# Will this change to a Trainium2 kernel pass its check?

The kernel runs 3 model parts in a row (pythia, gemma, granited) on the 8 cores of one Trainium2 chip. It is written with Tile and Bass and kept as a source tree under src/, which a build step joins into one file. The check builds it, runs it in the instruction-level simulator with the race detector on, and compares the outputs with a reference. The source before the change passes.

## The change

~~~diff
--- a/src/granited/layer.py
+++ b/src/granited/layer.py
@@ -12,7 +12,6 @@
     def gather(self, name, src, key=None, pattern=GATHER, **sizes):
         window = next(w for w, spec in WINDOWS.items() if name in spec.buffers)
         getattr(self, window).gather(self.t[name][:], src, pattern, key, **sizes)
-        self.w.signal(self.nc.gpsimd)
         return self.t[name]
     def gather_rows(self, name, src, key):
         return self.gather(name, src, key, "R (i m) f -> S (R i) m f", m=CORES)
@@ -28,7 +27,7 @@
         self.w.until((0, "gu2"))
         self.tables = Tables(self)
     def build_early(self):
-        self.w.until((0, "d3"))
+        self.w.until((0, "d0"))
 def pick_rows(L, by_column, scale, out):
     junk = L.small("junk", [128, 32], F32)
     L.nc.vector.scalar_tensor_tensor(
--- a/src/granited/loads.py
+++ b/src/granited/loads.py
@@ -3,7 +3,7 @@
 from src.common.weights import stacked
 from src.granited.config import LAYERS
 from src.granited.plan import PAGES, pages
-PACE = {(0, "k0"): 8, (0, "q1"): 5}
+PACE = {(0, "k0"): 8, (0, "d1"): 6, (1, "d2"): 5}
 def layer_loads(ins, l):
     k = ins["k_past"][l].rearrange("(i b) o (h s) e -> (b h) i (o s e)", i=2, h=8)
     v = ins["v_past"][l].rearrange("(w c) o (h s) e -> (c h) w (o s e)", c=2, h=64)
--- a/src/granited/stage_decoder.py
+++ b/src/granited/stage_decoder.py
@@ -11,15 +11,15 @@
 LN_EXP, TANH = "natural_log_exp_and_others", "exp_and_others"
 INPUT = (
     "D00 D01 X00 rope D02 D03 X01 D04 D05 X02 D06 D07 X03 keys0 keys1 keys2 keys3 O D10 S0 D11 N0 F0 "
-    "D12 D13 D14 D15 D16 r0a begin first signal after L3 X10 X11 X12"
+    "D12 D13 D14 D15 D16 r0a begin first signal after L6 X10 X11 X12"
 )
 ORDERS = (
     "kv q score Y0 r0b open0 L1 soft D17 X13 turn mix r0c L2 tanh D20 D21 X20 D30 D31 X30 D22 input out "
-    "r0d L3 S1 D23 X21 N1 F1 D32 D33 X31 gate_up silu r0e L6 D24 D25 D34 D35 D26 down X22 X32 ahead send "
+    "r0d L3 S1 D23 X21 N1 F1 D32 D33 X31 gate_up silu r0e D24 D25 D34 D35 D26 down signal after L6 X22 X32 ahead send "
     "D27 D36 D37 X23 X33 next0 next1 next2 next3",
     "r1a open1 L8 kv q score r1b L4 soft w4 turn mix r1c tanh S2 w2 Y1 N2 w8 out r1d L1 S3 w2 N3 w6 gate_up behind F2 silu "
     "r1e L6 w16 down ahead send E open2 next0 next1 next2 next3",
-    "r2a kv behind F3 q score r2b soft w4 turn mix tanh w16 r2c out Y2 w10 r2d gate_up silu w10 r2e after Y3 down",
+    "r2a kv behind F3 q score r2b soft w4 turn mix tanh w16 r2c out Y2 w10 r2d gate_up silu sent w10 r2e after Y3 down",
 )
 def begin(L, y):
     L.tables.take_x(y)
@@ -50,6 +50,7 @@
         run_script(order, {
             **stages, **beside, "L": lambda n: L.w.burst(n), "after": lambda: L.w.burst(0, L.w.given),
             "behind": lambda: behind_arrival(L), "signal": lambda: L.w.signal(L.nc.tensor),
+            "sent": lambda: L.w.signal(L.nc.gpsimd),
             "w": lambda *digits: L.consts.warm_up(L.bank("warming"), int("".join(map(str, digits)))),
             "begin": lambda: begin(L, before.y), "open": lambda n: open_window(L, n, before),
             "keys": lambda n: prep_keys(L, l, n), "next": lambda n: prep_keys(L, l + 1, n),
~~~

## Review

The change moves signals, waits and load pacing. The question here is where signal, until, burst, given and PACE are defined and used in src.

~~~text
$ grep -rnE 'signal|\.until\(|burst|given|PACE|behind' src
src/pythia/stage_attention.py:29:    L.stream.follow("pythia", late_loads(L)).until("late")
src/gemma/layer.py:27:        self.loads.until("gains")
src/gemma/stage_attention.py:46:    L.loads.until("gate_up0")
src/gemma/stage_up.py:61:    section = L.loads.until("gate_up1")
src/gemma/stage_up.py:63:    L.loads.until("gate_up2")
src/gemma/stage_up.py:64:    L.loads.until("w_down3")
src/common/stream.py:3:from src.common.order import behind
src/common/stream.py:5:PACED = 8
src/common/stream.py:30:        behind(self.tc, section, inst.ins, why)
src/common/stream.py:38:            self.paced = self.paced or self.stream.take(PACED)
src/common/stream.py:57:        self.tiles, self.bursts = {}, 0
src/common/stream.py:58:        self.signals, self.given = None, 0
src/common/stream.py:59:    def issue(self, name, loads, signals=0):
src/common/stream.py:61:            if signals:
src/common/stream.py:62:                self.stream.nc.sync.wait_ge(self.signals, signals)
src/common/stream.py:72:    def burst(self, n, signals=0):
src/common/stream.py:73:        self.bursts += 1
src/common/stream.py:74:        self.issue(f"burst{self.bursts}", [next(self.loads) for _ in range(n)], signals)
src/common/stream.py:75:    def signal(self, engine):
src/common/stream.py:76:        self.signals = self.signals or self.stream.tc.alloc_semaphore(f"{self.owner}_signals")
src/common/stream.py:77:        engine.nop().then_inc(self.signals, 1)
src/common/stream.py:78:        self.given += 1
src/common/order.py:18:def behind(tc, later, earlier, why):
src/common/order.py:25:        behind(tc, nop.ins, ins, "wait here, not at the exit")
src/common/columns.py:45:        columns.window.behind_arrival(columns.output.store(where, self.every, by_all))
src/common/columns.py:73:            columns.window.behind_arrival(first)
src/common/exchange.py:86:    def behind_arrival(self, reader):
src/common/exchange.py:87:        for signal in self.cc.barrier_signals:
src/common/exchange.py:88:            no_dep(self.exchange.tc, reader.ins, signal, "the arrival comes after the entry barrier")
src/granited/layer.py:15:        self.w.signal(self.nc.gpsimd)
src/granited/layer.py:28:        self.w.until((0, "gu2"))
src/granited/layer.py:31:        self.w.until((0, "d3"))
src/granited/loads.py:6:PACE = {(0, "k0"): 8, (0, "q1"): 5}
src/granited/loads.py:36:            pace = PACE.get((l, key)) or pace
src/granited/stage_decoder.py:3:from src.common.order import behind, run_script, see_all
src/granited/stage_decoder.py:14:    "D12 D13 D14 D15 D16 r0a begin first signal after L3 X10 X11 X12"
src/granited/stage_decoder.py:20:    "r1a open1 L8 kv q score r1b L4 soft w4 turn mix r1c tanh S2 w2 Y1 N2 w8 out r1d L1 S3 w2 N3 w6 gate_up behind F2 silu "
src/granited/stage_decoder.py:22:    "r2a kv behind F3 q score r2b soft w4 turn mix tanh w16 r2c out Y2 w10 r2d gate_up silu w10 r2e after Y3 down",
src/granited/stage_decoder.py:27:def behind_arrival(L):
src/granited/stage_decoder.py:28:    behind(L.tc, L.nc.gpsimd.nop().ins, L.arrived.ins, "leave the DMA engines to the gather")
(42 lines in all)
~~~

The grep placed signal, burst and issue in src/common/stream.py lines 57 to 78, and PACE in src/granited/loads.py line 6. How does the stream issue, pace and wait?

~~~text
$ cat -n src/common/stream.py | sed -n '1,80p'
1	from collections import deque
2	from contextlib import contextmanager
3	from src.common.order import behind
4	LANES = 16
5	PACED = 8
6	class Load:
7	    def __init__(self, key, tiles, moves, pace=0):
8	        self.key, self.moves, self.pace = key, moves, pace
9	        self.tiles = tiles if isinstance(tiles, list) else [tiles]
10	class Stream:
11	    def __init__(self, tc):
12	        self.tc, self.nc = tc, tc.nc
13	        self.ring = deque(tc.alloc_semaphore(f"lane{n}") for n in range(LANES))
14	        self.seen = []
15	    def take(self, n):
16	        lanes = [self.ring[i] for i in range(n)]
17	        self.ring.rotate(-n)
18	        return lanes
19	    @contextmanager
20	    def section(self, name):
21	        done = {}
22	        with self.tc.tile_critical(name=name, done=done) as section:
23	            yield Section(self, done, section)
24	        self.seen.append(section)
25	    def follow(self, owner, loads):
26	        return LoadList(self, owner, loads)
27	    def load(self, queue, out, in_):
28	        self.seen.append(queue.dma_start(out=out, in_=in_).ins)
29	    def hold_section(self, section, inst, why):
30	        behind(self.tc, section, inst.ins, why)
31	class Section:
32	    def __init__(self, stream, done, critical):
33	        self.stream, self.done, self.critical = stream, done, critical
34	        self.count, self.paced, self.turn = {}, None, 0
35	    def issue(self, load):
36	        sp, last = self.stream.nc.sync, {}
37	        if load.pace:
38	            self.paced = self.paced or self.stream.take(PACED)
39	        else:
40	            (lane,) = self.stream.take(1)
41	            if lane in self.count:
42	                sp.wait_ge(lane, self.count[lane])
43	        for out, in_ in load.moves:
44	            if load.pace:
45	                lane = self.paced[self.turn % load.pace]
46	                self.turn += 1
47	            if load.pace and lane in self.count:
48	                sp.wait_ge(lane, self.count[lane])
49	            sp.dma_start(out=out, in_=in_).then_inc(lane, 16)
50	            self.count[lane] = last[lane] = self.count.get(lane, 0) + 16
51	        for lane, count in last.items():
52	            self.done.setdefault((lane, count), []).extend(load.tiles)
53	        return last
54	class LoadList:
55	    def __init__(self, stream, owner, loads):
56	        self.stream, self.owner, self.loads = stream, owner, iter(loads)
57	        self.tiles, self.bursts = {}, 0
58	        self.signals, self.given = None, 0
59	    def issue(self, name, loads, signals=0):
60	        with self.stream.section(f"{self.owner}_{name}") as section:
61	            if signals:
62	                self.stream.nc.sync.wait_ge(self.signals, signals)
63	            for load in loads:
64	                section.issue(load)
65	        self.tiles.update((load.key, load.tiles[0]) for load in loads)
66	        return section.critical
67	    def until(self, key):
68	        loads = []
69	        while not loads or loads[-1].key != key:
70	            loads.append(next(self.loads))
71	        return self.issue(key if isinstance(key, str) else "_".join(map(str, key)), loads)
72	    def burst(self, n, signals=0):
73	        self.bursts += 1
74	        self.issue(f"burst{self.bursts}", [next(self.loads) for _ in range(n)], signals)
75	    def signal(self, engine):
76	        self.signals = self.signals or self.stream.tc.alloc_semaphore(f"{self.owner}_signals")
77	        engine.nop().then_inc(self.signals, 1)
78	        self.given += 1
79	    def __getitem__(self, key):
80	        return self.tiles[key]
~~~

LoadList.signal adds 1 to self.signals and counts given at lines 75 to 78 of src/common/stream.py. Which loads does the granited list hold, in what order, and into which tiles?

~~~text
$ cat -n src/granited/loads.py | sed -n '1,70p'
1	from src.common.names import BF16, P
2	from src.common.stream import Load
3	from src.common.weights import stacked
4	from src.granited.config import LAYERS
5	from src.granited.plan import PAGES, pages
6	PACE = {(0, "k0"): 8, (0, "q1"): 5}
7	def layer_loads(ins, l):
8	    k = ins["k_past"][l].rearrange("(i b) o (h s) e -> (b h) i (o s e)", i=2, h=8)
9	    v = ins["v_past"][l].rearrange("(w c) o (h s) e -> (c h) w (o s e)", c=2, h=64)
10	    o = stacked(ins["w_o"][l])
11	    rows = {n: ins[n][l].rearrange("(q m) n -> q (m n)", q=128) for n in ("w_k", "w_v", "w_q", "w_gate", "w_up", "w_down")}
12	    one = lambda src: ((2048,), [((slice(None),), src)])
13	    two = lambda a, b: ((2, a.shape[1]), [((0,), a), ((1,), b)])
14	    slots = lambda src: ((8, 256), [((s,), src[:, s]) for s in (slice(0, 4), slice(4, 8))])
15	    cut = lambda n, width=2048: slice(width * n, width * (n + 1))
16	    loads = {"kv": two(rows["w_k"], rows["w_v"])}
17	    loads.update((f"k{n}", one(k[:, n])) for n in range(2))
18	    loads.update((f"q{n}", one(rows["w_q"][:, cut(n)])) for n in range(2))
19	    loads.update((f"d{n}", one(rows["w_down"][:, cut(n)])) for n in range(4))
20	    loads.update((f"gu{n}", two(*(rows[w][:, cut(n)] for w in ("w_gate", "w_up")))) for n in range(4))
21	    for key, src in (("v", v), ("o", o)):
22	        loads.update((f"{key}{n}", slots(src[:, cut(n, 8)])) for n in range(2))
23	    return loads
24	def short_runs(moves):
25	    for out, in_ in moves:
26	        if len(out.shape) > 2:
27	            yield out, in_
28	            continue
29	        out, in_ = (ap.rearrange("p (x y c) -> p y x c", y=2, c=256) for ap in (out, in_))
30	        yield from ((out[:, y], in_[:, y]) for y in range(2))
31	def all_loads(L):
32	    loads = [layer_loads(L.ins, l) for l in range(LAYERS)]
33	    pace = None
34	    for stage in PAGES:
35	        for l, key, _ in pages(stage):
36	            pace = PACE.get((l, key)) or pace
37	            shape, moves = loads[l][key]
38	            t = L.place(f"{key}_{l}", [P, *shape], BF16)
39	            moves = [(t[(slice(None), *where)], src) for where, src in moves]
40	            yield Load((l, key), t, moves if stage == "g_up" else list(short_runs(moves)), pace)
~~~

The diff showed burst and signal used in src/granited/stage_decoder.py. What does each token of the order scripts do there?

~~~text
$ cat -n src/granited/stage_decoder.py | sed -n '1,80p'
1	from src.common.handover import Output
2	from src.common.names import BF16
3	from src.common.order import behind, run_script, see_all
4	from src.common.pe import copy_in_turn, transposes
5	from src.gemma import stage_down as down
6	from src.granited.attend import mix, scores, softmax, turn
7	from src.granited.config import B, LAYERS
8	from src.granited.mlp import down_proj, gate_up, gather_hid, out_proj
9	from src.granited.project import alloc_keys, prep_keys, project_kv, project_q
10	from src.granited.residual import Residual, first_x
11	LN_EXP, TANH = "natural_log_exp_and_others", "exp_and_others"
12	INPUT = (
13	    "D00 D01 X00 rope D02 D03 X01 D04 D05 X02 D06 D07 X03 keys0 keys1 keys2 keys3 O D10 S0 D11 N0 F0 "
14	    "D12 D13 D14 D15 D16 r0a begin first signal after L3 X10 X11 X12"
15	)
16	ORDERS = (
17	    "kv q score Y0 r0b open0 L1 soft D17 X13 turn mix r0c L2 tanh D20 D21 X20 D30 D31 X30 D22 input out "
18	    "r0d L3 S1 D23 X21 N1 F1 D32 D33 X31 gate_up silu r0e L6 D24 D25 D34 D35 D26 down X22 X32 ahead send "
19	    "D27 D36 D37 X23 X33 next0 next1 next2 next3",
20	    "r1a open1 L8 kv q score r1b L4 soft w4 turn mix r1c tanh S2 w2 Y1 N2 w8 out r1d L1 S3 w2 N3 w6 gate_up behind F2 silu "
21	    "r1e L6 w16 down ahead send E open2 next0 next1 next2 next3",
22	    "r2a kv behind F3 q score r2b soft w4 turn mix tanh w16 r2c out Y2 w10 r2d gate_up silu w10 r2e after Y3 down",
23	)
24	def begin(L, y):
25	    L.tables.take_x(y)
26	    L.residual = Residual(L)
27	def behind_arrival(L):
28	    behind(L.tc, L.nc.gpsimd.nop().ins, L.arrived.ins, "leave the DMA engines to the gather")
29	def open_window(L, n, before):
30	    if n == 0:
31	        L.open_window("gathers0", *down.place_others(before))
32	        before.end[2] = before.end[3] = L.gathers0
33	    elif n == 1:
34	        L.open_window("gathers1")
35	    else:
36	        L.open_window("gathers2", down.place_last(before))
37	        before.end[4] = L.gathers2
38	def out(L, l):
39	    L.x = L.residual.send(f"xm{l}", out_proj(L, l))[:]
40	def send(L, l):
41	    L.x = L.residual.send(f"xa{l + 1}", L.y)[:]
42	def ahead(L):
43	    alloc_keys(L)
44	    L.nc.scalar.preload_act_table_set(LN_EXP)
45	def run(L, before, beside):
46	    L.nc.scalar.preload_act_table_set(LN_EXP)
47	    alloc_keys(L)
48	    for l, order in enumerate((INPUT + " " + ORDERS[0], *ORDERS[1:])):
49	        stages = {f"r{l}{part}": (lambda stage: lambda: L.arena.enter(stage))(f"r{l}{part}") for part in "abcde"}
50	        run_script(order, {
51	            **stages, **beside, "L": lambda n: L.w.burst(n), "after": lambda: L.w.burst(0, L.w.given),
52	            "behind": lambda: behind_arrival(L), "signal": lambda: L.w.signal(L.nc.tensor),
53	            "w": lambda *digits: L.consts.warm_up(L.bank("warming"), int("".join(map(str, digits)))),
54	            "begin": lambda: begin(L, before.y), "open": lambda n: open_window(L, n, before),
55	            "keys": lambda n: prep_keys(L, l, n), "next": lambda n: prep_keys(L, l + 1, n),
56	            "rope": lambda: L.tables.rope(L.psum()), "first": lambda: first_x(L),
57	            "kv": lambda: project_kv(L, l), "q": lambda: project_q(L, l), "score": lambda: scores(L, l),
58	            "soft": lambda: softmax(L, l), "turn": lambda: turn(L, l), "mix": lambda: mix(L, l),
59	            "tanh": lambda: L.nc.scalar.preload_act_table_set(TANH), "input": lambda: L.residual.load(L.tables.x_own),
60	            "out": lambda: out(L, l), "gate_up": lambda: gate_up(L, l), "silu": lambda: gather_hid(L, l), "ahead": lambda: ahead(L),
61	            "down": lambda: down_proj(L, l), "send": lambda: send(L, l),
62	        }, nc=L.nc)
63	    see_all(L.tc, L.nc.sync, [*L.stream.seen, *L.exchange.seen])
64	    finish(L, L.residual.last(L.y))
65	def finish(L, res):
66	    nc = L.nc
67	    o = L.small("osb", [B, 128, 2], BF16)
68	    for t in range(2):
69	        ps = L.ring("products", [B, 128], BF16)
70	        transposes(nc, [(ps[:], res[:, 32 * t : 32 * t + 32])], L.ident[:])
71	        copy_in_turn(nc, t + 1)(o[:, :, t], ps[:])
72	    y = Output(L, L.gather("last", o[:].rearrange("b q t -> b (q t)"), "o"))
73	    y.store(slice(None), y.tile[:].rearrange("b r n -> b (r n)"), by_all=True, queue=nc.scalar)
74	    L.exchange.settle()
~~~

The first grep showed self.w.signal and self.w.until in src/granited/layer.py lines 15, 28 and 31. What do gather, load_early and build_early do there?

~~~text
$ cat -n src/granited/layer.py | sed -n '1,60p'
1	from src.common.exchange import GATHER
2	from src.common.names import ALU, CORES, F32, P
3	from src.common.program import Layer
4	from src.granited.loads import all_loads
5	from src.granited.plan import WINDOWS
6	from src.granited.tables import Tables
7	class Granited(Layer):
8	    def __init__(self, program):
9	        super().__init__(program, "granited", WINDOWS)
10	    def psum(self):
11	        return self.ring("products", [P, 512], F32)
12	    def gather(self, name, src, key=None, pattern=GATHER, **sizes):
13	        window = next(w for w, spec in WINDOWS.items() if name in spec.buffers)
14	        getattr(self, window).gather(self.t[name][:], src, pattern, key, **sizes)
15	        self.w.signal(self.nc.gpsimd)
16	        return self.t[name]
17	    def gather_rows(self, name, src, key):
18	        return self.gather(name, src, key, "R (i m) f -> S (R i) m f", m=CORES)
19	    def source(self, tag, shape, dtype, align=32):
20	        self.exchange.settle_key(tag)
21	        return self.small(tag, shape, dtype, align=align)
22	    def weight(self, l, tag, slot):
23	        tile, n = self.w[l, f"{tag}{slot // 8}"], slot % 8
24	        return tile[:, n] if tag in ("v", "o") else tile[:, 256 * n : 256 * (n + 1)]
25	    def load_early(self):
26	        self.program.rank_on("gpsimd")
27	        self.w = self.stream.follow("granited", all_loads(self))
28	        self.w.until((0, "gu2"))
29	        self.tables = Tables(self)
30	    def build_early(self):
31	        self.w.until((0, "d3"))
32	def pick_rows(L, by_column, scale, out):
33	    junk = L.small("junk", [128, 32], F32)
34	    L.nc.vector.scalar_tensor_tensor(
35	        junk[:], by_column, scale, L.tables.stack32, op0=ALU.mult, op1=ALU.mult, accum_out=out
36	    )
~~~

Those files showed that the change removes the gpsimd signal of each gather, stops build_early at d0, and rewrites the scripts. Where does src/granited/plan.py define PAGES, pages and WINDOWS?

~~~text
$ grep -rnE . src/granited/plan.py
1:from src.common.arena import area, banks
2:from src.common.exchange import Spec
3:from src.common.names import CORES, P
4:from src.granited.config import B
5:AREAS = {
6:    "gathered0": area(77.5, 5, "r0b", "r1a"),
7:    "gathered1": area(12, 5, "r1a", "r2a"),
8:    "gathered2": area(114.75, 8, "r1e", "r2e"),
9:    "table32": area(151.5, 0.75, "g_up", "r2e"),
10:    "consts": area(72, 5, "g_up", "r2e"),
11:    "kt": area(135.5, 8.25, "g_down", "r2a"),
12:    "small": area(31.5, 9, "r0a", "r2e"),
13:    "products": banks(4, 4, "g_up", "r2e"),
14:    "keys": banks(4, 4, "g_down", "r2e"),
15:    "warming": banks(0, 1, "r1a", "r2e"),
16:}
17:PAGES = {
18:    "g_up": {0: "k0 58.5 k1 54 kv 63 q0 67.5 v0 147.5 v1 20.5 o0 161.5 o1 165.5 gu0 174.5 gu1 182.5 gu2 190.5"},
19:    "g_down": {0: "q1 77.5 gu3 87 d0 95 d1 99 d2 127.5 d3 131.5", 1: "k0 40.5 k1 44.5 kv 48.5"},
20:    "r0b": {1: "q0 54"},
21:    "r0c": {1: "q1 147.5 v0 20.5"},
22:    "r0d": {1: "v1 161.5 o0 165.5 o1 0"},
23:    "r0e": {1: "gu0 4 gu1 174.5 gu2 182.5 gu3 190.5 d0 87 d1 91"},
24:    "r1a": {1: "d2 95 d3 99", 2: "k0 127.5 k1 131.5 kv 40.5 q0 44.5 q1 104.5 v0 108.5"},
25:    "r1b": {2: "v1 48.5 o0 54 o1 147.5 gu0 152.5"},
26:    "r1d": {2: "gu1 161.5"},
27:    "r1e": {2: "gu2 174.5 gu3 182.5 d0 77.5 d1 20.5 d2 0 d3 4"},
28:}
29:LAST_USE = {"kv": "a", "q": "a", "v": "b", "o": "c", "gu": "d", "d": "e"}
30:def pages(stage):
31:    for l, words in PAGES[stage].items():
32:        words = words.split()
33:        yield from ((l, key, float(at)) for key, at in zip(words[::2], words[1::2]))
34:for stage in PAGES:
35:    for l, key, at in pages(stage):
36:        tag = key.rstrip("0123456789")
37:        last = (f"r{l - 1}e" if l else "g_down") if tag == "k" else f"r{l}{LAST_USE[tag]}"
38:        AREAS[f"{key}_{l}"] = area(at, 8 if tag == "gu" else 4, stage, last)
39:WINDOWS = {}
40:for n, names in enumerate(("mix0 xm0 hid0 xa1", "mix1 xm1 hid1 xa2", "mix2 xm2 hid2")):
(44 lines in all)
~~~

Pages of plan.py give list order: q1 gu3 d0 d1 d2 d3 of layer 0 and k0 k1 kv of layer 1 in g_down, so L6 after the first signal takes d1, d2, d3, k0, k1, kv. How does src/common/arena.py place tiles?

~~~text
$ cat -n src/common/arena.py | sed -n '1,80p'
1	from itertools import combinations
2	from typing import NamedTuple
3	import concourse.bass as bass
4	from src.common.names import F32, P, size_of
5	KB = 1024
6	SBUF_BYTES = 831 * 256
7	BANK = 2048
8	PSUM_BYTES = 8 * BANK
9	DMA_ALIGN = 256
10	class Area(NamedTuple):
11	    start: int
12	    size: int
13	    first: str
14	    last: str
15	    banks: bool = False
16	    def meets(self, other):
17	        return self.start < other.start + other.size and other.start < self.start + self.size
18	def area(start_kb, size_kb, first, last=None):
19	    return Area(int(start_kb * KB), int(size_kb * KB), first, last or first)
20	def banks(start, count, first, last=None):
21	    return Area(start * BANK, count * BANK, first, last or first, banks=True)
22	class Arena:
23	    def __init__(self, tc, stages, plans):
24	        self.tc, self.order = tc, {stage: n for n, stage in enumerate(stages)}
25	        self.areas = {(owner, name): a for owner, plan in plans.items() for name, a in plan.items()}
26	        self.now, self.stage = 0, stages[0]
27	        self.check()
28	    def check(self):
29	        for who, a in self.areas.items():
30	            assert a.start + a.size <= (PSUM_BYTES if a.banks else SBUF_BYTES), f"area {who} ends too high"
31	        sbuf = {who: a for who, a in self.areas.items() if not a.banks}
32	        for (x, a), (y, b) in combinations(sbuf.items(), 2):
33	            together = self.order[a.first] <= self.order[b.last] and self.order[b.first] <= self.order[a.last]
34	            assert not (together and a.meets(b)), (
35	                f"areas {x} and {y} are live together and share bytes; free then: "
36	                + str(self.free(max(a.first, b.first, key=self.order.get)))
37	            )
38	    def free(self, stage):
39	        n, at, gaps = self.order[stage], 0, []
40	        live = [a for a in self.areas.values() if not a.banks and self.order[a.first] <= n <= self.order[a.last]]
41	        for a in sorted(live) + [Area(SBUF_BYTES, 0, stage, stage)]:
42	            if a.start > at:
43	                gaps.append((at / KB, (a.start - at) / KB))
44	            at = max(at, a.start + a.size)
45	        return gaps
46	    def __enter__(self):
47	        self._sb = self.tc.tile_pool(name="arena", bufs=1)
48	        self._ps = self.tc.tile_pool(name="banks", bufs=1, space=bass.MemoryType.PSUM)
49	        self.sb, self.ps = self._sb.__enter__(), self._ps.__enter__()
50	        return self
51	    def __exit__(self, *args):
52	        self._ps.__exit__(*args)
53	        self._sb.__exit__(*args)
54	    def enter(self, stage):
55	        assert self.order[stage] >= self.now, stage
56	        self.now, self.stage = self.order[stage], stage
57	    def tile(self, owner, name, shape, dtype, at, bufs):
58	        a = self.areas[owner, name]
59	        assert self.order[a.first] <= self.now <= self.order[a.last], f"{owner}'s area {name} is not live"
60	        slot = -(-size_of(shape, dtype) // BANK) * BANK if a.banks else size_of(shape, dtype)
61	        assert at + bufs * slot <= a.size, f"{owner}'s area {name} is too small"
62	        place = f"{owner}_{name}_{at}"
63	        pool = self.ps if a.banks else self.sb
64	        return pool.tile(list(shape), dtype, name=place, tag=place, bufs=bufs, offset=a.start + at)
65	class Places:
66	    def __init__(self, arena, owner):
67	        self.arena, self.owner, self.shelves = arena, owner, {}
68	    def place(self, area, shape, dtype, at=0, bufs=1):
69	        assert at % 32 == 0, (area, at)
70	        return self.arena.tile(self.owner, area, shape, dtype, at, bufs)
71	    def bank(self, area, shape=(P, 512), dtype=F32, n=0):
72	        return self.arena.tile(self.owner, area, shape, dtype, n * BANK, 1)
73	    def ring(self, area, shape, dtype=F32):
74	        return self.arena.tile(self.owner, area, shape, dtype, 0, self.arena.areas[self.owner, area].size // BANK)
75	    def shelf(self, area):
76	        if area not in self.shelves:
77	            self.shelves[area] = Shelf(self, area)
78	        return self.shelves[area]
79	class Shelf:
80	    def __init__(self, places, area):
~~~

The arena refuses shared bytes only for SBUF areas live together. The call in src/common/stream.py line 22 is tc.tile_critical with a done table. What do the docs say on the order of the scheduler?

~~~text
$ grep -rnE 'tile_critical|alloc_semaphore|program order|priority' docs
(library or docs, not printed)
~~~

Which scheduler mode does the source set, and where?

~~~text
$ grep -rnE 'Tile[A-Z]|tile\.|schedule|in_order|issue_after|keep_order' src
src/main.py:8:from src.schedule import SHARED, STAGES, run
src/main.py:14:    with Program(tc, ins, outs, STAGES, PLANS) as program, tc.manual_schedule():
~~~

src/main.py line 14 sets tc.manual_schedule. src/granited/layer.py takes GATHER from src/common/exchange.py. On which engine do gathers run and which semaphores do they use?

~~~text
$ cat -n src/common/exchange.py | sed -n '1,80p'
1	from typing import NamedTuple
2	import concourse.bass as bass
3	from concourse.libnrt import PhysicalAddress, get_dma_mask_from_physical, logical_to_physical_core_id
4	from src.common.names import CORES, ENG, GROUP
5	from src.common.order import no_dep
6	GATHER = "R p f -> S p R f"
7	SCATTER = "R p S f -> S p R f"
8	RING = 72
9	IN_FLIGHT = 6
10	DMA_ENGINES = 16
11	class Spec(NamedTuple):
12	    buffers: dict
13	    arrivals: int
14	    counted: bool = False
15	    @property
16	    def slots(self):
17	        return self.arrivals + (IN_FLIGHT if self.counted else 0)
18	class Exchange:
19	    def __init__(self, tc):
20	        self.tc, self.nc = tc, tc.nc
21	        self.sent = []
22	        self.seen = []
23	        self.windows = 0
24	    def open(self, name, buffers, slots, counted=False):
25	        self.windows += 1
26	        return Window(self, name, buffers, slots, counted)
27	    def settle(self, left=0):
28	        while len(self.sent) > left:
29	            self.wait_sent(0)
30	    def settle_key(self, key):
31	        for i in reversed(range(len(self.sent))):
32	            if self.sent[i][4] == key:
33	                self.wait_sent(i)
34	    def wait_sent(self, i):
35	        window, slot, n, source, _ = self.sent.pop(i)
36	        window.cc.wait_inc(slot, n, acquire_for_writing=[source], block_collective=True)
37	        window.free_sent.append(slot)
38	class Window:
39	    def __init__(self, exchange, name, buffers, slots, counted):
40	        self.exchange, self.counted = exchange, counted
41	        every = [b[:] for b in buffers]
42	        sems = RING if exchange.windows == 1 else slots
43	        with exchange.tc.collective(replica_groups=GROUP, sems=sems, shared_outs=every, stream=name) as cc:
44	            cc.wait_entry_barrier(synchronizes=every)
45	        self.cc, self.free, self.free_sent = cc, list(cc.sems)[-slots:], []
46	    def slot(self):
47	        return self.free.pop(0)
48	    def sent_slot(self):
49	        if not self.counted:
50	            return None
51	        self.exchange.settle(IN_FLIGHT - 1)
52	        return self.free_sent.pop() if self.free_sent else self.slot()
53	    def gather(self, out, in_, pattern, key=None, **sizes):
54	        self._broadcast("repeat", out, in_, pattern, key, sizes)
55	    def scatter(self, out, in_, pattern, key=None, **sizes):
56	        self._broadcast("rearrange", out, in_, pattern, key, sizes)
57	    def _broadcast(self, form, out, in_, pattern, key, sizes):
58	        sent, recv = self.sent_slot(), self.slot()
59	        inc = self.cc.remote_dma_broadcast_einops(
60	            out, in_, remote_sem=recv, local_sem=sent, sizes=sizes or None, **{form: pattern}
61	        )
62	        self.exchange.seen.append(self.cc.wait_inc(recv, inc, acquire=[out]).ins)
63	        if self.counted:
64	            n = self.exchange.nc.gpsimd.remote_dma_broadcast_local_sem_inc
65	            self.exchange.sent.append((self, sent, n, in_, key))
66	        else:
67	            self.exchange.seen.append(self.cc.last_trigger.ins)
68	    def send(self, moves_of, engines, out, source, arrivals, key=None):
69	        sent, recv = self.sent_slot(), self.slot()
70	        ends = set()
71	        for arm in self.exchange.tc.SwitchCoreId([ENG.Pool], n=128):
72	            rank = arm.logical % CORES
73	            moves = moves_of(rank)
74	            self.cc.remote_dma_fused(transfers_to(arm, moves, recv.sem, engines), local_sem=sent)
75	            ends.add(len(moves) * engines)
76	            if arrivals(rank):
77	                self.cc.wait_inc(recv, arrivals(rank), acquire=[out])
78	        (end,) = ends
79	        self.exchange.sent.append((self, sent, end, source, key))
80	    def to_pair(self, halves, mine):
~~~

Gathers go through src/common/exchange.py lines 57 to 67. The imports of src/granited/stage_decoder.py name src/granited/mlp.py for down_proj, gate_up, gather_hid and out_proj. What tensor-engine work and which weights stand in them?

~~~text
$ cat -n src/granited/mlp.py | sed -n '1,60p'
1	from src.common.arena import DMA_ALIGN
2	from src.common.names import ACTF, ALU, BF16, F32
3	from src.common.norms import half_inverse_root_dve
4	from src.common.pe import accumulate, grouped
5	from src.granited.config import B, D, EPS
6	from src.granited.layer import pick_rows
7	from src.granited.residual import sum_squares, take
8	def out_proj(L, l):
9	    y, mix = L.psum(), L.mix
10	    for t in range(2):
11	        accumulate(L.nc, y[:, 32 * t : 32 * t + 32], [
12	            (L.weight(l, "o", j)[:, t::2], mix[:, j // 2, 32 * (j % 2) : 32 * (j % 2) + 32]) for j in range(16)
13	        ])
14	    return y[:, 0:64]
15	def gate_up(L, l):
16	    nc = L.nc
17	    take(L, L.x.rearrange("p m (t b) -> p (m t) b", b=B), 1, l)
18	    gu = L.gu = L.psum()
19	    st = L.small("stm", [128, 8], F32)
20	    columns = lambda i, j: L.w[l, f"gu{i // 4}"][:, :, 512 * (i % 4) + 128 * j : 512 * (i % 4) + 128 * j + 128]
21	    for i in grouped(nc, gu[:, 0:256], 16, lambda i, j: (L.xg[:, i], columns(i, j))):
22	        if i == 0:
23	            L.arrived = nc.tensor.nop()
24	        if i == 6:
25	            pick_rows(L, sum_squares(L), 1.0 / D, st[:, 0:1])
26	            L.rh, L.rr = half_inverse_root_dve(nc, st, EPS)
27	def gather_hid(L, l):
28	    nc, gu = L.nc, L.gu
29	    th = L.small("th", [128, 128], F32)
30	    nc.scalar.activation(th[:], gu[:, 0:128], ACTF.Tanh, scale=L.rh)
31	    ga = L.small("ga", [128, 128], F32)
32	    nc.vector.scalar_tensor_tensor(ga[:], th[:], 1.0, gu[:, 0:128], op0=ALU.add, op1=ALU.mult)
33	    hid = L.small("hid", [128, 128], BF16)
34	    nc.vector.scalar_tensor_tensor(hid[:], ga[:], L.rr, gu[:, 128:256], op0=ALU.mult, op1=ALU.mult)
35	    ht = L.source("ht", [128, 128], BF16, DMA_ALIGN)
36	    nc.vector.transpose(ht[:], hid[:].rearrange("p (f t) -> p t f", t=4))
37	    L.hid = L.gather_rows(f"hid{l}", ht[:], "ht")
38	def down_proj(L, l):
39	    hid, y = L.hid, L.psum()
40	    for t in range(2):
41	        if t:
42	            L.arrived = L.nc.tensor.nop()
43	        accumulate(L.nc, y[:, B * t : B * t + B], [
44	            (
45	                L.weight(l, "d", j)[:, t::2],
46	                hid[:, j // 4, B * (j % 4) : B * (j % 4) + B],
47	            )
48	            for j in range(32)
49	        ])
50	    L.y = y[:, 0:64]
~~~

down_proj in src/granited/mlp.py lines 38 to 50 reads the d weights and L.hid on the tensor engine. What do the docs say on the order that manual_schedule keeps?

~~~text
$ grep -rnE 'manual_schedule|Manual schedule' docs/trainium-docs/programming-models/02-tile.md
(library or docs, not printed)
~~~

By the docs, inside manual_schedule without engines= every engine issues in traced order. That Pool waits for the source of the hid2 gather stays likely. Does the changed kernel pass the check?

## Verdict

1. The change delays d1, d2, d3 of layer 0 and the r0e burst, paces them differently, and drops the gather signals. The PE signal in r0a stays, and two are added: PE after down in r0e, Pool in r2d.
2. Counts: the waits ask for 1, 2 and 3. manual_schedule without engines= keeps each engine's traced order. d1 to d3 are issued on SP after wait 1 and down reads them (mlp.py 38-50), so signal 2 follows wait 1. Signal 3 follows the hid2 gather, whose data follow signal 2 on PE and weights loaded after wait 2. That Pool waits there for ht is likely.
3. Deadlock: each wait on SP stands behind its increment in the trace, and down needs loads issued earlier, so no cycle shows.
4. Memory: both lists still take nine loads for g_down and six for r0e inside their areas. Later placement moves no byte, and pool waits order the overlaps.
5. Pace: d1 of layer 0 and d2 of layer 1 each begin a section; stream.py 47-50 waits for a lane before its reuse within a section, so the done values stay true with 8, 6 or 5 lanes.
6. The heaviest risk is the mix of PE and Pool increments; step 2 orders it. The kernel likely passes.

Forecast: passes.

## The check

~~~text
tile_stack_pythia_gemma_granited.py: 50 modules, 2454 lines
Relative error of output 0 in the simulator: 3.907e-03
Relative error of output 1 in the simulator: 6.517e-03
Relative error of output 2 in the simulator: 7.707e-03
1 passed
~~~

## What the pass rests on

The check passed, so the count order held in the simulator. The pass does not show which order carries it. The Pool increment stands in r2d, after the hid2 gather of the last layer. Does the detector object when that increment can meet the wait for 2?

The semaphore granited_signals takes increments from PE and Pool. SP waits for 2 after down of layer 0, and the Pool increment stands in r2d, behind work that needs layer 0's down. The patch moves sent to just behind that wait in r0e. Pool then likely needs just the hid0 gather's trigger ahead of it, which nothing read orders behind the second PE signal. One PE and one Pool increment could meet the wait for 2, while all counts stay 1, 2 and 3.

~~~diff
--- a/src/granited/stage_decoder.py
+++ b/src/granited/stage_decoder.py
@@ -15,11 +15,11 @@
 )
 ORDERS = (
     "kv q score Y0 r0b open0 L1 soft D17 X13 turn mix r0c L2 tanh D20 D21 X20 D30 D31 X30 D22 input out "
-    "r0d L3 S1 D23 X21 N1 F1 D32 D33 X31 gate_up silu r0e D24 D25 D34 D35 D26 down signal after L6 X22 X32 ahead send "
+    "r0d L3 S1 D23 X21 N1 F1 D32 D33 X31 gate_up silu r0e D24 D25 D34 D35 D26 down signal after sent L6 X22 X32 ahead send "
     "D27 D36 D37 X23 X33 next0 next1 next2 next3",
     "r1a open1 L8 kv q score r1b L4 soft w4 turn mix r1c tanh S2 w2 Y1 N2 w8 out r1d L1 S3 w2 N3 w6 gate_up behind F2 silu "
     "r1e L6 w16 down ahead send E open2 next0 next1 next2 next3",
-    "r2a kv behind F3 q score r2b soft w4 turn mix tanh w16 r2c out Y2 w10 r2d gate_up silu sent w10 r2e after Y3 down",
+    "r2a kv behind F3 q score r2b soft w4 turn mix tanh w16 r2c out Y2 w10 r2d gate_up silu w10 r2e after Y3 down",
 )
 def begin(L, y):
     L.tables.take_x(y)
~~~

The build should accept the patch, and the race detector should stop the run with a SemaphoreRace on granited_signals, at the SP wait for 2, between the PE and the Pool increment.

~~~text
tile_stack_pythia_gemma_granited.py: 50 modules, 2454 lines
E   concourse.bass_interp.WorkerRaceCondition: Worker process crashed during simulation: 2 (exit code 1), 4 (exit code 1), 6 (exit code 1), 7 (exit code 1), 8 (exit code 1)
E   Worker 2 raised bass_rust.SemaphoreRace: PE (I-7824) increments semaphore 195:granited_signals from 2 to 3 and is not ordered after SP (I-9778)'s wait for it >= 2, which can be met by Pool (I-7830) (incremented it to 2) and also by this update: on hardware the wait may pass after either.
E   (The other workers' errors are in this exception's `raised`, and on stderr.)
1 failed
~~~

## Why

In the changed kernel, the wait of SP on granited_signals for 2, in r0e of src/granited/stage_decoder.py, counts two PE increments. The one Pool increment, sent, is traced in r2d behind silu, whose hid2 gather sends data computed after layer 0's down. That version passed. With sent moved directly behind the wait, the detector raised SemaphoreRace: Pool could bring the semaphore to 2, and PE's increment from 2 to 3 was not ordered after the wait. The run bears out that the place of sent matters, but does not isolate which link orders it in r2d; the moved loads and pace were not isolated either. To carry away: the run failed where an increment traced behind a wait could stand in for one that the wait counted, and the versions that passed had no such report.

Read before the verdict: src/common/stream.py:1-80, src/granited/loads.py:1-70, src/granited/stage_decoder.py:1-80, src/granited/layer.py:1-60, src/common/arena.py:1-80, src/common/exchange.py:1-80, src/granited/mlp.py:1-60.
